# Will this change to a Trainium2 kernel pass its check?

The kernel runs 3 model parts in a row (sana, mpt1b, qwenmoe) on the 8 cores of one Trainium2 chip. It is written with Tile and Bass and kept as a source tree under src/, which a build step joins into one file. The check builds it, runs it in the instruction-level simulator with the race detector on, and compares the outputs with a reference. The source before the change passes.

## The change

~~~diff
--- a/src/common/consts.py
+++ b/src/common/consts.py
@@ -15,18 +15,19 @@
     "eps": ("keep", 832, (P, 4), F32),
     "vecs": ("keep", 864, (ROWS, P), BF),
     "smask": ("keep", 1120, (P, 132), BF),
+    "delta": ("keep", 17504, (P, 16, 16), BF),
+    "pick": ("keep", 18016, (P, 16), BF),
+    "tables": ("work", 27808, (P, 532), F32),
 }
 EPS = (1e-5, 1e-6, -0.5)
 def tables(k):
-    heads = np.arange(P) // 32
-    same = heads[:, None] == heads[None, :]
-    mask = np.concatenate([same, heads[:, None] == np.arange(4)[None, :]], axis=1)
-    k.table["eye"] = k.nc.inline_tensor(np.eye(P, dtype=np.float32), name="eye")
-    k.table["smask"] = k.nc.inline_tensor(mask.astype(np.float32), name="smask")
+    heads, one = np.arange(P) // 32, np.eye(16)
+    same = np.concatenate([heads[:, None] == heads[None, :], heads[:, None] == np.arange(4)[None, :]], axis=1)
+    columns = [np.eye(P), same, np.tile(one.reshape(1, -1), (P, 1)), np.tile(one, (8, 1))]
+    k.table["tables"] = k.nc.inline_tensor(np.concatenate(columns, axis=1).astype(np.float32), name="tables")
 def load(k):
     nc, b = k.nc, k.buf
-    nc.gpsimd.dma_start(out=b["ident"][:], in_=k.table["eye"][:, :]).then_inc(k.sem("ident"), 16)
-    nc.gpsimd.dma_start(out=b["smask"][:], in_=k.table["smask"][:, :]).then_inc(k.sem("smask"), 16)
+    nc.scalar.dma_start(out=b["tables"][:], in_=k.table["tables"][:, :]).then_inc(k.sem("tables"), 16)
     nc.vector.memset(b["vecs"][:], 0.0).then_inc(k.sem("const"), 1)
     nc.vector.memset(b["ones"][:], 1.0).then_inc(k.sem("const"), 1)
     for i, e in enumerate(EPS):
@@ -40,9 +41,17 @@
             parts.append((b["vecs"][row + whole : row + whole + 1, 0 : length % P], source[whole * P : length].unsqueeze(0)))
         for out, in_ in parts:
             nc.scalar.dma_start(out=out, in_=in_).then_inc(k.sem("vecs"), 16)
+def cast_tables(k):
+    nc, b = k.nc, k.buf
+    nc.vector.wait_ge(k.sem("tables"), 16)
+    at = 0
+    for name, width in (("ident", P), ("smask", 132), ("delta", 256), ("pick", 16)):
+        out = b[name][:].rearrange("p a c -> p (a c)") if name == "delta" else b[name][:]
+        nc.vector.tensor_copy(out, b["tables"][:, at : at + width]).then_inc(k.sem("cast"), 1)
+        at += width
 def turn_vectors(k):
     nc, b = k.nc, k.buf
-    nc.tensor.wait_ge(k.sem("ident"), 16)
+    nc.tensor.wait_ge(k.sem("cast"), 1)
     nc.tensor.wait_ge(k.sem("vecs"), 16 * VECTOR_PARTS)
     bank = k.bank[SIDE][:].bitcast(BF)
     flip(nc, bank, [b["vecs"][:, :]], b["ident"]).then_inc(k.full[SIDE], 1)
--- a/src/common/pe.py
+++ b/src/common/pe.py
@@ -7,4 +7,7 @@
         rows, w = block.shape[0], block.shape[1]
         last = nc.tensor.transpose(bank[0:w, j * pitch : j * pitch + rows], block, ident[0:rows, 0:rows])
     return last
+def warm(k, n):
+    for _ in range(n):
+        k.nc.tensor.matmul(k.bank[7][:, 0:128], k.buf["ident"][:], k.buf["ident"][:], start=True, stop=True)
 
--- a/src/common/section.py
+++ b/src/common/section.py
@@ -6,12 +6,14 @@
             self.used = (*self.used, name)
         return super().__getitem__(name)
 @contextmanager
-def section(k, name):
+def section(k, name, apart=()):
     end = k.sem("done." + name)
     k.buf.used = ()
     done = {(end, 1): []}
     with k.tc.tile_critical(name=name, done=done):
         yield
         k.nc.gpsimd.nop().then_inc(end, 1)
-        done[(end, 1)] += [k.buf[n][:] for n in k.buf.used]
+        done[(end, 1)] += [k.buf[n][:] for n in k.buf.used if n not in apart]
+        for n in apart:
+            done[(k.sem("done." + n), 1)] = [k.buf[n][:]]
 
--- a/src/mpt1b/ln_in.py
+++ b/src/mpt1b/ln_in.py
@@ -6,10 +6,9 @@
 OTHER = ((range(0, 5), True), (range(5, 10), True), (range(10, 16), False))
 NORM = ln_rows.RowNorm("mln", 512, 0, LN_IN, (FIRST, OTHER, OTHER), DIM, G_A, None)
 def _rows(k, i):
-    return k.buf["y0"][:, i + 1].rearrange("p r c -> p (r c)")[:, 0:DIM]
+    return k.buf[f"y0_{i + 1}"][:].rearrange("p r c -> p (r c)")[:, 0:DIM]
 def keep_residual(k, i):
-    rows = k.buf["y0"][:, i + 1].rearrange("p r c -> p (r c)")
-    k.nc.sync.wait_ge(arrival(k, "y0", i + 1), 16)
+    rows = k.buf[f"y0_{i + 1}"][:].rearrange("p r c -> p (r c)")
     k.nc.sync.dma_start(out=k.buf["m.res"][:, i, :], in_=rows[:, bass.ds(k.core * COLS, COLS)]).then_inc(k.sem(f"m.res{i}"), 16)
 def measure(k, i):
     k.nc.vector.wait_ge(arrival(k, "y0", i + 1), 16)
@@ -21,4 +20,8 @@
     ln_rows.normalize(k, NORM, i, _rows(k, i), k.buf["m.z"][:, i % 2, :])
 def turn(k, i):
     ln_rows.turn(k, NORM, i, k.buf["m.z"][:, i % 2, :], k.buf["m.h"][:, i])
+def wait_read(k, engine):
+    engine.wait_ge(k.sem("mln_z"), 3)
+    for i in range(3):
+        engine.wait_ge(k.sem(f"m.res{i}"), 16)
 
--- a/src/qwenmoe/attend.py
+++ b/src/qwenmoe/attend.py
@@ -10,10 +10,9 @@
     nc.tensor.wait_ge(k.free[4 + m % 3], m // 3)
     blocks = [b["q.qb"][:, HEAD * h : HEAD * (h + 1)] for h in range(2)]
     flip(nc, bank, blocks, b["ident"], pitch=TOKENS).then_inc(k.full[4 + m % 3], 1)
-    nc.vector.wait_ge(k.sem("delta"), 16)
     nc.vector.wait_ge(k.full[4 + m % 3], m // 3 + 1)
     queries = bank[:, 0:32].rearrange("p (h b) -> p h b", h=2).unsqueeze(3).to_broadcast([P, 2, TOKENS, TOKENS])
-    own = b["q.delta"][:].unsqueeze(1).to_broadcast([P, 2, TOKENS, TOKENS])
+    own = b["delta"][:].unsqueeze(1).to_broadcast([P, 2, TOKENS, TOKENS])
     nc.vector.tensor_tensor(b["q.qm"][:], queries, own, op=ALU.mult).then_inc(k.free[4 + m % 3], 1)
 def score(k):
     nc, b, v, m = k.nc, k.buf, k.sem("att_v"), F_QUERY
@@ -60,7 +59,7 @@
     flip(nc, bank, blocks, b["ident"], pitch=TOKENS).then_inc(k.full[4 + m % 3], 1)
     nc.vector.wait_ge(k.full[4 + m % 3], m // 3 + 1)
     probs = bank[:, 0:64].rearrange("p (g b) -> p g b", g=4).unsqueeze(3).to_broadcast([P, 4, TOKENS, TOKENS])
-    own = b["q.delta"][:].unsqueeze(1).to_broadcast([P, 4, TOKENS, TOKENS])
+    own = b["delta"][:].unsqueeze(1).to_broadcast([P, 4, TOKENS, TOKENS])
     nc.vector.tensor_tensor(b["q.pm"][:], probs, own, op=ALU.mult).then_inc(k.free[4 + m % 3], 1)
 def mix(k):
     nc, b, m, n = k.nc, k.buf, F_PROBS, MIX
--- a/src/qwenmoe/keys.py
+++ b/src/qwenmoe/keys.py
@@ -1,16 +1,7 @@
-import numpy as np
 from src.common.kit import BF, P
 from src.common.pe import flip
 from src.common.stream import filled
-from src.qwenmoe.config import KEYS, TOKENS
-def table(k):
-    one = np.eye(TOKENS, dtype=np.float32)
-    k.table["delta"] = k.nc.inline_tensor(one.reshape(1, -1), name="delta")
-    k.table["pick"] = k.nc.inline_tensor(np.tile(one, (8, 1)), name="pick")
-def load(k):
-    source = k.table["delta"][:, :].to_broadcast([P, TOKENS * TOKENS])
-    k.nc.gpsimd.dma_start(out=k.buf["q.delta"][:].rearrange("p b m -> p (b m)"), in_=source).then_inc(k.sem("delta"), 16)
-    k.nc.gpsimd.dma_start(out=k.buf["q.pick"][:], in_=k.table["pick"][:, :]).then_inc(k.sem("pick"), 16)
+from src.qwenmoe.config import KEYS
 def turn(k, g):
     nc = k.nc
     m, slot = KEYS[g], f"q.K{g // 4}"
--- a/src/qwenmoe/plan.py
+++ b/src/qwenmoe/plan.py
@@ -1,7 +1,7 @@
 from src.common.kit import BF, F32, P
 from src.common.stream import TAIL, narrow
 from src.mpt1b import config as mpt
-from src.qwenmoe.config import CHUNKS, COLS, EXTRA, PAST, QK, ROWS, TOKENS
+from src.qwenmoe.config import CHUNKS, COLS, EXTRA, PAST, QK, ROWS, TOKENS, V
 from src.sana import config as sana
 CORE = ("core_a", "core_b", "hbm")
 SHARDS = {
@@ -10,8 +10,6 @@
     "qwenmoe_k_past": (None, CORE, None, None), "qwenmoe_v_past": (None, CORE, None, None),
 }
 EARLY_BUFFERS = {
-    "q.delta": ("keep", 17504, (P, TOKENS, TOKENS), BF),
-    "q.pick": ("keep", 18016, (P, TOKENS), BF),
     "q.xr": ("ring", TAIL, (TOKENS, 8, COLS), BF),
     "q.xs": ("ring", TAIL + 4096, (ROWS, COLS), BF),
 }
@@ -60,9 +58,9 @@
 def loads(k):
     i, square = k.ins, (CHUNKS, COLS)
     keys = _cache_loads(k, "k", (narrow(0), narrow(1)), (sana.KV + 6, sana.KV + 7))
-    places = {"q": (narrow(10), mpt.V[2]), "k": (narrow(11), mpt.OUT[2]), "v": (("work", 0), mpt.ATTEND[2] + 1)}
+    places = {"q": (("c", 0), None), "k": (("c", 8192), None), "v": (narrow(10), mpt.V[2])}
     first = [(f"q.w{n}", at, square, _chunks(i[f"qwenmoe_w_{n}"][:, :]), after) for n, (at, after) in places.items()]
-    values = _cache_loads(k, "v", (("c", 0), ("c", 8192)), (None, None))
-    last = [("q.wo", narrow(10), square, _chunks(i["qwenmoe_w_o"][:, :]), QK)]
+    values = _cache_loads(k, "v", (("c", 0), ("c", 8192)), (QK, QK))
+    last = [("q.wo", narrow(10), square, _chunks(i["qwenmoe_w_o"][:, :]), V)]
     return keys, first, values + last
 
--- a/src/qwenmoe/rows.py
+++ b/src/qwenmoe/rows.py
@@ -12,7 +12,6 @@
     gather_tokens(k, k.buf["q.parts"][:], k.buf["m.part"][1:ROWS:2, 0, :], arrival(k, "qpart", 0))
 def add_up(k):
     nc, b = k.nc, k.buf
-    nc.tensor.wait_ge(k.sem("pick"), 16)
     nc.tensor.wait_ge(arrival(k, "qx", 0), 16)
     nc.tensor.wait_ge(arrival(k, "qpart", 0), 16)
     residual = b["q.xr"][:].rearrange("t r c -> t (r c)")
@@ -20,7 +19,7 @@
         n, cols = SUM + c, slice(512 * c, 512 * (c + 1))
         acc = k.bank[n % 4][0:TOKENS, :]
         nc.tensor.wait_ge(k.free[n % 4], n // 4)
-        nc.tensor.matmul(acc, b["q.pick"][:], b["q.parts"][:, cols], start=True, stop=False)
+        nc.tensor.matmul(acc, b["pick"][:], b["q.parts"][:, cols], start=True, stop=False)
         nc.tensor.matmul(acc, b["ident"][0:TOKENS, 0:TOKENS], residual[:, cols], start=False, stop=True).then_inc(k.full[n % 4], 1)
         engine, copy = (nc.scalar, nc.scalar.copy) if c % 2 else (nc.vector, nc.vector.tensor_copy)
         engine.wait_ge(k.full[n % 4], n // 4 + 1)
--- a/src/sana/down.py
+++ b/src/sana/down.py
@@ -11,5 +11,9 @@
     nc.vector.wait_ge(k.full[n % 4], n // 4 + 1)
     nc.vector.tensor_tensor(b["ys"][:, t, :], acc, b["x1"][:, t, :], op=ALU.add).then_inc(k.free[n % 4], 1)
     nc.gpsimd.wait_ge(k.free[n % 4], n // 4 + 1)
-    gather_rows(k, b["y0"][:, t], b["ys"][:, t, :], arrival(k, "y0", t))
+    gather_rows(k, b[f"y0_{t}"][:], b["ys"][:, t, :], arrival(k, "y0", t))
+def gathered(k):
+    for t in DOWN_ORDER:
+        k.nc.sync.wait_ge(arrival(k, "y0", t), 16)
+        k.nc.sync.nop().then_inc(k.sem(f"done.y0_{t}"), 1)
 
--- a/src/sana/ln_in.py
+++ b/src/sana/ln_in.py
@@ -6,8 +6,8 @@
 OTHER = ((range(0, 5), True), (range(5, 10), True), (range(10, 18), False))
 NORM = ln_rows.RowNorm("ln", 448, 0, LN_IN, (FIRST, OTHER, OTHER, OTHER), DIM, G_A, B_A)
 def load(k, t):
-    rows = k.ins["sana_x"][t * P : (t + 1) * P, :]
-    k.nc.sync.dma_start(out=k.buf["x"][:, t, :], in_=rows).then_inc(k.sem(f"x{t}"), 16)
+    queue, rows = k.nc.sync if t >= 2 else k.nc.scalar, k.ins["sana_x"][t * P : (t + 1) * P, :]
+    queue.dma_start(out=k.buf["x"][:, t, :], in_=rows).then_inc(k.sem(f"x{t}"), 16)
 def measure(k, t):
     k.nc.vector.wait_ge(k.sem(f"x{t}"), 16)
     ln_rows.measure(k, NORM, t, k.buf["x"][:, t, :])
--- a/src/sana/mix.py
+++ b/src/sana/mix.py
@@ -1,5 +1,6 @@
 from src.common.arena import SIDE
-from src.common.kit import ALU, BF, P
+from src.common.exchange import arrival
+from src.common.kit import ALU, P
 from src.common.outbox import post, turn_out
 from src.sana.config import F_MIX, F_QUERY, GROUPS, MIX, STATE
 def attend(k, t):
@@ -36,4 +37,7 @@
     nc.scalar.copy(b["mixR"][:, t, :], bank[0:32, 256:384]).then_inc(k.free[4 + m % 3], 1)
     nc.gpsimd.wait_ge(k.free[4 + m % 3], m // 3 + 1)
     post(k, b["mixT"], b["mixO"], b["mixR"], "mix", t)
+def wait_gathered(k, engine):
+    for t in range(4):
+        engine.wait_ge(arrival(k, "mix", t), 32)
 
--- a/src/sana/plan.py
+++ b/src/sana/plan.py
@@ -13,7 +13,7 @@
     "mixT": ("b", 0, (P, TILES, CHUNKS, P), BF),
     "h2T": ("a", 0, (P, TILES, CHUNKS, P), BF),
     "hidT": ("b", 0, (P, TILES, CHUNKS, P), BF),
-    "y0": ("c", 0, (P, TILES, 8, COLS), BF),
+    **{f"y0_{t}": ("c", 4480 * t, (P, 8, COLS), BF) for t in range(TILES)},
     "brow": ("keep", 1408, (1, BROW), BF),
     "xres": ("keep", 4832, (P, TILES, COLS), BF),
     "x1": ("keep", 7072, (P, TILES, COLS), F32),
--- a/src/sana/state.py
+++ b/src/sana/state.py
@@ -15,7 +15,7 @@
                 rhs = b["vt"][:, t, cols] if right is None else right
                 last = nc.tensor.matmul(out, b["kt"][:, t, cols], rhs, start=t == 0, stop=t == TILES - 1)
     last.then_inc(k.full[SIDE], 1)
-    nc.vector.wait_ge(k.sem("smask"), 16)
+    nc.vector.wait_ge(k.sem("cast"), 4)
     nc.vector.wait_ge(k.full[SIDE], STATE + 1)
     for g, w in GROUPS:
         state, ksum = bank[0:w, 129 * g : 129 * g + w], bank[0:w, 129 * g + 128 : 129 * g + 129]
--- a/src/sana/up.py
+++ b/src/sana/up.py
@@ -26,4 +26,7 @@
     nc.vector.tensor_copy(b["hidR"][0:24, t, :], bank[0:24, 256:384]).then_inc(k.free[4 + m % 3], 1)
     nc.gpsimd.wait_ge(k.free[4 + m % 3], m // 3 + 1)
     post(k, b["hidT"], b["hidO"], b["hidR"], "hid", t)
+def wait_input(k, engine):
+    for t in range(4):
+        engine.wait_ge(arrival(k, "h2", t), 32)
 
--- a/src/schedule.py
+++ b/src/schedule.py
@@ -1,5 +1,5 @@
 from contextlib import ExitStack
-from src.common import acts, consts, exchange, stream
+from src.common import acts, consts, exchange, pe, stream
 from src.common.arena import open_arena, place
 from src.common.kit import Kit, P
 from src.common.section import section
@@ -27,27 +27,35 @@
         open_arena(stack, k)
         consts.tables(k)
         alibi.table(k)
-        keys.table(k)
         for buffers in (consts.BUFFERS, plan.BUFFERS, m_plan.BUFFERS, m_plan.MLP_BUFFERS, q_plan.EARLY_BUFFERS, q_plan.BUFFERS):
             place(k, buffers)
         first = plan.loads(k)
         m_first, m_ups, m_downs = m_plan.loads(k)
         q_keys, q_first, q_last = q_plan.loads(k)
         stream.place_loads(k, [*first, *m_first, *q_keys, *m_ups, *m_downs, *q_first, *q_last])
-        with section(k, "rows"):
+        tiles = [f"y0_{t}" for t in range(4)]
+        with section(k, "sana", apart=tiles):
             sana_loads(k, [*first, *m_first])
             sana_attention(k)
+            mix.wait_gathered(k, k.nc.sync)
+            stream.issue(k, q_keys[0:1])
             sana_mlp(k)
+            up.wait_input(k, k.nc.sync)
+            stream.issue(k, q_keys[1:2])
+            down.gathered(k)
+        for t in (1, 2, 3, 0):
+            store_rows(k, 0, t, k.buf[tiles[t]])
+        with section(k, "mpt"):
             for i in range(3):
                 m_ln_in.keep_residual(k, i)
-            stream.issue(k, [*q_keys, *m_ups, *m_downs[0:2]])
+            stream.issue(k, [*m_ups, *m_downs[0:2]])
+            m_ln_in.wait_read(k, k.nc.sync)
+            stream.issue(k, q_first[0:2])
             mpt_attention(k)
             m_up.wait_input(k, k.nc.sync)
-            stream.issue(k, [*m_downs[2:4], *q_first])
+            stream.issue(k, [*m_downs[2:4], *q_first[2:3]])
         with section(k, "mlp"):
             mpt_mlp(k)
-        for t in range(4):
-            store_rows(k, 0, t, k.buf["y0"][:, t])
         with section(k, "tokens"):
             qwen_scores(k, q_last)
         store_rows(k, 1, 0, k.buf["m.y1_0"])
@@ -62,26 +70,28 @@
     ln_in.load(k, 1)
     k.core = k.nc.sync.partition_id()
     k.head0 = plan.first_column(k.nc.sync, k.core)
-    stream.issue(k, loads[0:2])
+    stream.issue(k, loads[0:1])
     project.load_head_rows(k)
-    ln_in.load(k, 2)
-    ln_in.load(k, 3)
+    stream.issue(k, loads[1:2])
+    consts.load(k)
+    for t in (2, 3):
+        ln_in.load(k, t)
     stream.issue(k, loads[2:3])
     out.load(k)
     stream.issue(k, loads[3:])
-    consts.load(k)
     project.load_column_rows(k)
     alibi.load(k)
-    keys.load(k)
 def sana_attention(k):
     acts.use(k, acts.LOG_EXP)
     state.clear(k)
     ln_mid.clear(k)
     up.clear(k)
     ln_in.measure(k, 0)
+    consts.cast_tables(k)
     ln_in.normalize(k, 0)
     ln_in.measure(k, 1)
     consts.turn_vectors(k)
+    pe.warm(k, 40)
     ln_in.turn(k, 0)
     for t in range(4):
         project.keys(k, t)
@@ -145,11 +155,12 @@
     m_ln_in.turn(k, 0)
     for i in range(3):
         qkv.keys(k, i)
+        if i < 2:
+            m_ln_in.measure(k, i + 1)
+            m_ln_in.normalize(k, i + 1)
         if i:
             attend.score(k, i - 1)
         if i < 2:
-            m_ln_in.measure(k, i + 1)
-            m_ln_in.normalize(k, i + 1)
             m_ln_in.turn(k, i + 1)
         else:
             attend.mix(k, 0)
@@ -177,8 +188,6 @@
         keys.turn(k, g)
     for m in keys.KEYS[5:]:
         k.nc.gpsimd.wait_ge(k.free[4 + m % 3], m // 3 + 1)
-    for t in range(4):
-        k.nc.gpsimd.wait_ge(exchange.arrival(k, "y0", t), 16)
 def mpt_mlp(k):
     acts.use(k, acts.GELU)
     q_project.load(k)
~~~

## Review

The diff moves the table loads, splits y0 into four tiles and splits one section into two. The first question, from the hunks in src/schedule.py: in what order do the sections, loads and engine steps stand around these changes?

~~~text
$ cat -n src/schedule.py | sed -n '20,99p'
20	from src.sana import down, ln_in, ln_mid, mix, out, plan, project, state, up
21	SENDS = (1 + 4 * 8) + (3 * 5 + 1) + 4
22	def store_rows(k, out, t, name):
23	    k.nc.sync.dma_start(out=k.outs[out][t * P : (t + 1) * P, :], in_=name.rearrange("p r c -> p (r c)"))
24	def run(tc, ins, outs):
25	    with ExitStack() as stack:
26	        k = Kit(tc, ins, outs)
27	        open_arena(stack, k)
28	        consts.tables(k)
29	        alibi.table(k)
30	        keys.table(k)
31	        for buffers in (consts.BUFFERS, plan.BUFFERS, m_plan.BUFFERS, m_plan.MLP_BUFFERS, q_plan.EARLY_BUFFERS, q_plan.BUFFERS):
32	            place(k, buffers)
33	        first = plan.loads(k)
34	        m_first, m_ups, m_downs = m_plan.loads(k)
35	        q_keys, q_first, q_last = q_plan.loads(k)
36	        stream.place_loads(k, [*first, *m_first, *q_keys, *m_ups, *m_downs, *q_first, *q_last])
37	        with section(k, "rows"):
38	            sana_loads(k, [*first, *m_first])
39	            sana_attention(k)
40	            sana_mlp(k)
41	            for i in range(3):
42	                m_ln_in.keep_residual(k, i)
43	            stream.issue(k, [*q_keys, *m_ups, *m_downs[0:2]])
44	            mpt_attention(k)
45	            m_up.wait_input(k, k.nc.sync)
46	            stream.issue(k, [*m_downs[2:4], *q_first])
47	        with section(k, "mlp"):
48	            mpt_mlp(k)
49	        for t in range(4):
50	            store_rows(k, 0, t, k.buf["y0"][:, t])
51	        with section(k, "tokens"):
52	            qwen_scores(k, q_last)
53	        store_rows(k, 1, 0, k.buf["m.y1_0"])
54	        with section(k, "decode"):
55	            qwen_mix(k)
56	        for i in (1, 2):
57	            store_rows(k, 1, i, k.buf[f"m.y1_{i}"])
58	        k.nc.sync.dma_start(out=outs[2][:, :], in_=k.buf["q.y2"][:].rearrange("t r c -> t (r c)"))
59	def sana_loads(k, loads):
60	    exchange.open_doors(k)
61	    ln_in.load(k, 0)
62	    ln_in.load(k, 1)
63	    k.core = k.nc.sync.partition_id()
64	    k.head0 = plan.first_column(k.nc.sync, k.core)
65	    stream.issue(k, loads[0:2])
66	    project.load_head_rows(k)
67	    ln_in.load(k, 2)
68	    ln_in.load(k, 3)
69	    stream.issue(k, loads[2:3])
70	    out.load(k)
71	    stream.issue(k, loads[3:])
72	    consts.load(k)
73	    project.load_column_rows(k)
74	    alibi.load(k)
75	    keys.load(k)
76	def sana_attention(k):
77	    acts.use(k, acts.LOG_EXP)
78	    state.clear(k)
79	    ln_mid.clear(k)
80	    up.clear(k)
81	    ln_in.measure(k, 0)
82	    ln_in.normalize(k, 0)
83	    ln_in.measure(k, 1)
84	    consts.turn_vectors(k)
85	    ln_in.turn(k, 0)
86	    for t in range(4):
87	        project.keys(k, t)
88	        if t < 3:
89	            ln_in.normalize(k, t + 1)
90	            ln_in.turn(k, t + 1)
91	        if t < 2:
92	            ln_in.measure(k, t + 2)
93	        project.values(k, t)
94	    k.nc.gpsimd.wait_ge(k.sem("door"), 16)
95	    project.query(k, 0)
96	    state.gather(k)
97	    project.query(k, 1)
98	    project.turn_query(k, 0)
99	    mix.attend(k, 0)
~~~

The order is shown: consts.load stands at schedule.py:72 and keys.load at 75; section rows covers sana and mpt_attention, and section mlp covers mpt_mlp, both before the y0 stores. From the import of src.common.arena in src/sana/mix.py of the diff: how are buffers and banks placed, and how large is each region for the new work entry at 27808?

~~~text
$ cat -n src/common/arena.py | sed -n '1,60p'
1	from concourse import mybir
2	from src.common.kit import F32, P
3	BASE = 16_512
4	REGIONS = {"ring": 103_680, "a": 18_432, "b": 18_432, "c": 17_920, "keep": 18_432, "work": 35_904}
5	ACC, FLIP, SIDE = (0, 1, 2, 3), (4, 5, 6), 7
6	def start_of(region):
7	    names = list(REGIONS)
8	    return BASE + sum(REGIONS[n] for n in names[: names.index(region)])
9	def open_arena(stack, k):
10	    nc = k.nc
11	    assert nc.sbuf_base <= BASE, nc.sbuf_base
12	    slab = nc.sbuf_tensor("arena", [P, BASE + sum(REGIONS.values()) - nc.sbuf_base], mybir.dt.uint8)
13	    stack.enter_context(slab)
14	    for b in range(8):
15	        k.buf[f"bank{b}"] = stack.enter_context(nc.psum_tensor(f"bank{b}", [P, 512], F32))
16	    k.full = [k.sem(f"full{b}") for b in range(8)]
17	    k.free = [k.sem(f"free{b}") for b in range(8)]
18	def place(k, buffers):
19	    for name, (region, offset, shape, dtype) in buffers.items():
20	        size = dtype_size(dtype)
21	        for n in shape[1:]:
22	            size *= n
23	        assert offset % 32 == 0 and offset + size <= REGIONS[region], (name, offset, size)
24	        k.buf[name] = k.nc.alloc_sbuf_tensor_at(name, list(shape), dtype, offset=start_of(region) + offset)
25	def dtype_size(dtype):
26	    return 4 if dtype == F32 else 2
~~~

From the hunks in src/common/consts.py: what do vecs, its reader turn_vectors, the other keep entries and the const counts look like around the new cast_tables?

~~~text
$ cat -n src/common/consts.py | sed -n '1,60p'
1	import numpy as np
2	from src.common.arena import SIDE
3	from src.common.kit import BF, F32, P
4	from src.common.pe import flip
5	VECTORS = (
6	    ("sana_g_a", 0, 2240), ("sana_b_a", 18, 2240), ("sana_g_m", 36, 280), ("sana_b_m", 39, 280),
7	    ("mpt1b_g_a", 42, 2048), ("mpt1b_g_m", 58, 256), ("qwenmoe_g_a", 60, 2048),
8	)
9	ROWS = 76
10	VECTOR_PARTS = 11
11	BUFFERS = {
12	    "ident": ("keep", 0, (P, P), BF),
13	    "ones": ("keep", 256, (P, P), BF),
14	    "cols": ("keep", 512, (P, 80), F32),
15	    "eps": ("keep", 832, (P, 4), F32),
16	    "vecs": ("keep", 864, (ROWS, P), BF),
17	    "smask": ("keep", 1120, (P, 132), BF),
18	}
19	EPS = (1e-5, 1e-6, -0.5)
20	def tables(k):
21	    heads = np.arange(P) // 32
22	    same = heads[:, None] == heads[None, :]
23	    mask = np.concatenate([same, heads[:, None] == np.arange(4)[None, :]], axis=1)
24	    k.table["eye"] = k.nc.inline_tensor(np.eye(P, dtype=np.float32), name="eye")
25	    k.table["smask"] = k.nc.inline_tensor(mask.astype(np.float32), name="smask")
26	def load(k):
27	    nc, b = k.nc, k.buf
28	    nc.gpsimd.dma_start(out=b["ident"][:], in_=k.table["eye"][:, :]).then_inc(k.sem("ident"), 16)
29	    nc.gpsimd.dma_start(out=b["smask"][:], in_=k.table["smask"][:, :]).then_inc(k.sem("smask"), 16)
30	    nc.vector.memset(b["vecs"][:], 0.0).then_inc(k.sem("const"), 1)
31	    nc.vector.memset(b["ones"][:], 1.0).then_inc(k.sem("const"), 1)
32	    for i, e in enumerate(EPS):
33	        last = nc.vector.memset(b["eps"][:, i : i + 1], e)
34	    last.then_inc(k.sem("const"), 1)
35	    nc.scalar.wait_ge(k.sem("const"), 1)
36	    for name, row, length in VECTORS:
37	        whole, source = length // P, k.ins[name]
38	        parts = [(b["vecs"][row : row + whole, :], source[0 : whole * P].rearrange("(k p) -> k p", p=P))]
39	        if length % P:
40	            parts.append((b["vecs"][row + whole : row + whole + 1, 0 : length % P], source[whole * P : length].unsqueeze(0)))
41	        for out, in_ in parts:
42	            nc.scalar.dma_start(out=out, in_=in_).then_inc(k.sem("vecs"), 16)
43	def turn_vectors(k):
44	    nc, b = k.nc, k.buf
45	    nc.tensor.wait_ge(k.sem("ident"), 16)
46	    nc.tensor.wait_ge(k.sem("vecs"), 16 * VECTOR_PARTS)
47	    bank = k.bank[SIDE][:].bitcast(BF)
48	    flip(nc, bank, [b["vecs"][:, :]], b["ident"]).then_inc(k.full[SIDE], 1)
49	    nc.vector.wait_ge(k.full[SIDE], 1)
50	    nc.vector.tensor_copy(b["cols"][:, 0:ROWS], bank[:, 0:ROWS]).then_inc(k.free[SIDE], 1)
~~~

arena.py:4-5 gives SIDE as bank 7 and work as 35904 bytes, so tables (27808 + 532*4 = 29936) fits. consts.py:47-50 flips into bank 7 and the vector engine reads columns 0 to 75. Hazards: warm may overwrite bank 7 before that read; tables may share work bytes; renamed semaphores may keep old waiters; queue order may block. Which src lines touch SIDE, bank 7 or the renamed semaphores?

~~~text
$ grep -rnE 'SIDE|bank\[7\]|full\[7\]|free\[7\]|sem\("(ident|smask|pick|delta|cast|tables|const|vecs)"\)|q\.delta|q\.pick' src
src/mpt1b/down.py:1:from src.common.arena import SIDE
src/mpt1b/down.py:34:    total = k.bank[SIDE][:, 0:COLS]
src/mpt1b/down.py:36:    nc.tensor.wait_ge(k.free[SIDE], REDUCE + i)
src/mpt1b/down.py:37:    chain(nc, total, [(b["ident"][:, :], b["m.got"][:, i % 2, r, :]) for r in range(8)]).then_inc(k.full[SIDE], 1)
src/mpt1b/down.py:38:    nc.vector.wait_ge(k.full[SIDE], REDUCE + i + 1)
src/mpt1b/down.py:39:    nc.vector.tensor_tensor(b["m.ys"][:, i, :], total, b["m.x1"][:, i, :], op=ALU.add).then_inc(k.free[SIDE], 1)
src/mpt1b/down.py:40:    nc.gpsimd.wait_ge(k.free[SIDE], REDUCE + i + 1)
src/mpt1b/config.py:12:TURN, REDUCE, SIDE_END = 2, 5, 8
src/mpt1b/attend.py:1:from src.common.arena import SIDE
src/mpt1b/attend.py:9:    nc.tensor.wait_ge(k.free[SIDE], TURN + i + 1)
src/mpt1b/qkv.py:2:from src.common.arena import SIDE
src/mpt1b/qkv.py:16:        nc.scalar.wait_ge(k.full[SIDE], TURN + i - 1)
src/mpt1b/qkv.py:34:    nc.tensor.wait_ge(k.free[SIDE], TURN + i)
src/mpt1b/qkv.py:35:    bank = k.bank[SIDE][:].bitcast(BF)
src/mpt1b/qkv.py:36:    flip(nc, bank, [b["m.qk"][:, i % 2, P * g : P * (g + 1)] for g in range(4)], b["ident"]).then_inc(k.full[SIDE], 1)
src/mpt1b/qkv.py:37:    nc.vector.wait_ge(k.full[SIDE], TURN + i + 1)
src/mpt1b/qkv.py:39:    nc.vector.tensor_copy(out, bank[:, 0:512].rearrange("p (g f) -> p g f", g=4)).then_inc(k.free[SIDE], 1)
src/qwenmoe/project.py:1:from src.common.arena import SIDE
src/qwenmoe/project.py:16:    k.nc.sync.wait_ge(k.free[SIDE], REDUCE + 1)
src/qwenmoe/rows.py:15:    nc.tensor.wait_ge(k.sem("pick"), 16)
src/qwenmoe/rows.py:23:        nc.tensor.matmul(acc, b["q.pick"][:], b["q.parts"][:, cols], start=True, stop=False)
src/qwenmoe/plan.py:13:    "q.delta": ("keep", 17504, (P, TOKENS, TOKENS), BF),
src/qwenmoe/plan.py:14:    "q.pick": ("keep", 18016, (P, TOKENS), BF),
src/qwenmoe/attend.py:13:    nc.vector.wait_ge(k.sem("delta"), 16)
src/qwenmoe/attend.py:16:    own = b["q.delta"][:].unsqueeze(1).to_broadcast([P, 2, TOKENS, TOKENS])
src/qwenmoe/attend.py:63:    own = b["q.delta"][:].unsqueeze(1).to_broadcast([P, 4, TOKENS, TOKENS])
src/qwenmoe/keys.py:12:    k.nc.gpsimd.dma_start(out=k.buf["q.delta"][:].rearrange("p b m -> p (b m)"), in_=source).then_inc(k.sem("delta"), 16)
src/qwenmoe/keys.py:13:    k.nc.gpsimd.dma_start(out=k.buf["q.pick"][:], in_=k.table["pick"][:, :]).then_inc(k.sem("pick"), 16)
src/sana/mix.py:1:from src.common.arena import SIDE
src/sana/mix.py:9:        nc.tensor.wait_ge(k.free[SIDE], STATE + 1)
src/sana/config.py:12:STATE, SIDE_END = 1, 2
src/sana/project.py:31:        nc.tensor.wait_ge(k.sem("const"), 2)
src/sana/state.py:1:from src.common.arena import SIDE
src/sana/state.py:7:    nc, b, bank = k.nc, k.buf, k.bank[SIDE]
src/sana/state.py:10:    nc.tensor.wait_ge(k.free[SIDE], STATE)
src/sana/state.py:17:    last.then_inc(k.full[SIDE], 1)
src/sana/state.py:18:    nc.vector.wait_ge(k.sem("smask"), 16)
src/sana/state.py:19:    nc.vector.wait_ge(k.full[SIDE], STATE + 1)
src/sana/state.py:24:    last.then_inc(k.free[SIDE], 1)
src/sana/ln_in.py:2:from src.common.arena import SIDE
(56 lines in all)
~~~

From the placement check at arena.py:19-24, which tests alignment and the region limit but no overlap: which src entries lie in the work, c and keep regions near tables at 27808, the y0 tiles and delta at 17504?

~~~text
$ grep -rnE '\("(work|c|keep)", ?[^)]|y0' src
src/mpt1b/plan.py:14:    "m.res": ("keep", 4832, (P, TILES, COLS), BF),
src/mpt1b/plan.py:15:    "m.x1": ("keep", 7072, (P, TILES, COLS), F32),
src/mpt1b/plan.py:16:    "m.alibi": ("keep", 13120, (P, 2, 384), F32),
src/mpt1b/plan.py:17:    "m.slope": ("keep", 16192, (P, 2), BF),
src/mpt1b/plan.py:18:    "m.neg": ("keep", 17472, (P, 2), F32),
src/mpt1b/plan.py:19:    "mmidst": ("keep", 16224, (P, TILES, 1, 6), F32),
src/mpt1b/plan.py:20:    "mmidgot": ("keep", 16320, (P, TILES, 8, 6), F32),
src/mpt1b/plan.py:21:    "mlnst": ("keep", 16896, (P, TILES, 4, 6), F32),
src/mpt1b/plan.py:22:    "mlnmv": ("keep", 17184, (P, TILES, 2), F32),
src/mpt1b/plan.py:23:    "mlntmp": ("keep", 17216, (P, TILES), F32),
src/mpt1b/plan.py:24:    "mlnr": ("keep", 17248, (P, TILES), F32),
src/mpt1b/plan.py:25:    "mmidmv": ("keep", 17280, (P, TILES, 2), F32),
src/mpt1b/plan.py:26:    "mmidtmp": ("keep", 17312, (P, TILES), F32),
src/mpt1b/plan.py:27:    "mmidr": ("keep", 17344, (P, TILES), F32),
src/mpt1b/plan.py:28:    "m.max": ("keep", 17376, (P, 6), F32),
src/mpt1b/plan.py:29:    "m.sum": ("keep", 17408, (P, 6), F32),
src/mpt1b/plan.py:30:    "m.inv": ("keep", 17440, (P, 6), F32),
src/mpt1b/plan.py:31:    "m.qkT": ("work", 0, (P, 4, TILES * P), BF),
src/mpt1b/plan.py:32:    "m.v": ("work", 3072, (P, TILES, COLS), BF),
src/mpt1b/plan.py:33:    "m.s": ("work", 4608, (P, 2, 384), F32),
src/mpt1b/plan.py:34:    "m.p": ("work", 7680, (P, 2, 384), BF),
src/mpt1b/plan.py:35:    "m.pT": ("work", 9216, (P, 2, 384), BF),
src/mpt1b/plan.py:36:    "m.mixO": ("work", 10976, (P, TILES, COLS), BF),
src/mpt1b/plan.py:37:    "m.zs": ("work", 14048, (P, 2, COLS), BF),
src/mpt1b/plan.py:38:    "m.h2O": ("work", 15200, (P, TILES, COLS), BF),
src/mpt1b/plan.py:39:    "m.z": ("work", 24736, (P, 2, DIM), BF),
src/mpt1b/plan.py:40:    "m.gap": ("work", 24736, (P, 2, 384), F32),
src/mpt1b/plan.py:41:    "m.qk": ("work", 32928, (P, 2, 512), BF),
src/mpt1b/plan.py:45:    "m.got": ("work", 24736, (P, 2, 8, COLS), BF),
src/mpt1b/plan.py:48:    "m.ys": ("work", 12512, (P, TILES, COLS), BF),
src/mpt1b/plan.py:49:    "m.hid": ("work", 32928, (P, 2, 512), BF),
src/mpt1b/plan.py:50:    "m.hidT": ("work", 16736, (P, TILES, 8, P), BF),
src/mpt1b/ln_in.py:9:    return k.buf["y0"][:, i + 1].rearrange("p r c -> p (r c)")[:, 0:DIM]
src/mpt1b/ln_in.py:11:    rows = k.buf["y0"][:, i + 1].rearrange("p r c -> p (r c)")
src/mpt1b/ln_in.py:12:    k.nc.sync.wait_ge(arrival(k, "y0", i + 1), 16)
src/mpt1b/ln_in.py:15:    k.nc.vector.wait_ge(arrival(k, "y0", i + 1), 16)
src/qwenmoe/plan.py:13:    "q.delta": ("keep", 17504, (P, TOKENS, TOKENS), BF),
src/qwenmoe/plan.py:14:    "q.pick": ("keep", 18016, (P, TOKENS), BF),
src/qwenmoe/plan.py:20:    "q.rows": ("work", 8192, (TOKENS, 2048), BF),
src/qwenmoe/plan.py:23:    "q.qk": ("keep", 1408, (TOKENS, 4, 2, 64), F32),
(103 lines in all)
~~~

From the section hunk and store_rows at schedule.py:22-23: where do the semaphores and banks come from?

~~~text
$ grep -rnE 'def sem|self\.bank|bank =|def arrival|"done|class |clear_sem|sem_clear|m\.res|mln_z' src
src/mpt1b/plan.py:14:    "m.res": ("keep", 4832, (P, TILES, COLS), BF),
src/mpt1b/ln_in.py:13:    k.nc.sync.dma_start(out=k.buf["m.res"][:, i, :], in_=rows[:, bass.ds(k.core * COLS, COLS)]).then_inc(k.sem(f"m.res{i}"), 16)
src/mpt1b/up.py:26:    bank = k.bank[4 + m % 3][:].bitcast(BF)
src/mpt1b/attend.py:41:        bank = k.bank[4 + m % 3][:].bitcast(BF)
src/mpt1b/qkv.py:35:    bank = k.bank[SIDE][:].bitcast(BF)
src/mpt1b/out.py:15:    nc.vector.wait_ge(k.sem(f"m.res{i}"), 16)
src/mpt1b/out.py:17:    nc.vector.tensor_tensor(b["m.x1"][:, i, :], acc, b["m.res"][:, i, :], op=ALU.add).then_inc(k.free[n % 4], 1)
src/qwenmoe/rows.py:39:    bank = k.bank[4 + m % 3][:].bitcast(BF)
src/qwenmoe/attend.py:8:    bank = k.bank[4 + m % 3][:].bitcast(BF)
src/qwenmoe/attend.py:56:    bank = k.bank[4 + m % 3][:].bitcast(BF)
src/qwenmoe/attend.py:87:    bank = k.bank[4 + m % 3][:].bitcast(BF)
src/qwenmoe/keys.py:17:    bank = k.bank[4 + m % 3][:].bitcast(BF)
src/sana/mix.py:33:    bank = turn_out(k, m, b["ms"][:, t % 2, :], (128, 128, 32))
src/sana/project.py:60:    bank = k.bank[4 + m % 3][:].bitcast(BF)
src/sana/state.py:7:    nc, b, bank = k.nc, k.buf, k.bank[SIDE]
src/sana/up.py:23:    bank = turn_out(k, m, b["hs"][:, t % 2, :], BLOCKS)
src/common/section.py:2:class Named(dict):
src/common/section.py:10:    end = k.sem("done." + name)
src/common/kit.py:10:class Kit:
src/common/kit.py:20:    def sem(self, name):
src/common/kit.py:24:class _Banks:
src/common/ln_rows.py:6:class RowNorm:
src/common/ln_rows.py:35:        bank = k.bank[4 + m % 3][:].bitcast(BF)
src/common/consts.py:47:    bank = k.bank[SIDE][:].bitcast(BF)
src/common/exchange.py:4:def arrival(k, what, t):
src/common/ln_cols.py:8:class ColumnNorm:
src/common/ln_cols.py:43:    bank = turn_out(k, m, z[:, i % 2, :], s.blocks)
src/common/outbox.py:5:    bank = k.bank[4 + m % 3][:].bitcast(BF)
src/build.py:43:class Module:
src/build.py:112:            self.edit(n.lineno, line.index(n.name.encode(), line.index(b"class " if isinstance(n, ast.ClassDef) else b"def ", n.col_offset) + 4), n.name, self.prefix + n.name)
~~~

The grep shows sana/state.py:10 waits free[SIDE] for STATE and consts.py:48-50 holds no tensor wait after the flip. m.gap ends at 24736 + 2*384*4 = 27808, where tables starts. The list was cut, so from the y0 hunk in sana/plan.py: which sana tiles lie in work above 27808, in c and in keep near 17504?

~~~text
$ cat -n src/sana/plan.py | sed -n '1,75p'
1	import concourse.bass as bass
2	from src.common.kit import BF, F32, P
3	from src.common.stream import wide
4	from src.sana.config import BROW, CHUNKS, COLS, DIM, HEAD_COLS, REPEATED, TILES
5	CORE = ("core_a", "core_b", "hbm")
6	SHARDS = {
7	    "sana_w_o": (None, CORE), "sana_b_o": (CORE,), "sana_g_m": (CORE,), "sana_b_m": (CORE,),
8	    "sana_w_mup": (None, CORE), "sana_b_mup": (CORE,), "sana_w_mdown": (None, CORE), "sana_b_mdown": (CORE,),
9	}
10	BUFFERS = {
11	    "x": ("c", 0, (P, TILES, DIM), BF),
12	    "h": ("a", 0, (P, TILES, CHUNKS, P), BF),
13	    "mixT": ("b", 0, (P, TILES, CHUNKS, P), BF),
14	    "h2T": ("a", 0, (P, TILES, CHUNKS, P), BF),
15	    "hidT": ("b", 0, (P, TILES, CHUNKS, P), BF),
16	    "y0": ("c", 0, (P, TILES, 8, COLS), BF),
17	    "brow": ("keep", 1408, (1, BROW), BF),
18	    "xres": ("keep", 4832, (P, TILES, COLS), BF),
19	    "x1": ("keep", 7072, (P, TILES, COLS), F32),
20	    "lnst": ("keep", 11552, (P, TILES, 5, 6), F32),
21	    "lnmv": ("keep", 12032, (P, TILES, 2), F32),
22	    "lntmp": ("keep", 12064, (P, TILES), F32),
23	    "lnr": ("keep", 12096, (P, TILES), F32),
24	    "midst": ("keep", 12128, (P, TILES, 1, 6), F32),
25	    "midgot": ("keep", 12224, (P, TILES, 8, 6), F32),
26	    "midmv": ("keep", 12992, (P, TILES, 2), F32),
27	    "midtmp": ("keep", 13024, (P, TILES), F32),
28	    "midr": ("keep", 13056, (P, TILES), F32),
29	    "kt": ("work", 0, (P, TILES, HEAD_COLS), BF),
30	    "vt": ("work", 2304, (P, TILES, HEAD_COLS), BF),
31	    "qs": ("work", 4608, (P, 2, HEAD_COLS), BF),
32	    "qT": ("work", 5760, (P, 3, TILES * P), BF),
33	    "saug": ("work", 8832, (P, 3, 132), BF),
34	    "den": ("work", 9632, (P, 2, 3, 4), F32),
35	    "rec": ("work", 9728, (P, 2, 3, 4), F32),
36	    "ms": ("work", 9824, (P, 2, HEAD_COLS), BF),
37	    "mixO": ("work", 10976, (P, TILES, 256), BF),
38	    "mixR": ("work", 13024, (32, TILES, P), BF),
39	    "zs": ("work", 14048, (P, 2, HEAD_COLS), BF),
40	    "h2O": ("work", 15200, (P, TILES, 256), BF),
41	    "h2R": ("work", 17248, (32, TILES, P), BF),
42	    "hs": ("work", 18272, (P, 2, HEAD_COLS), BF),
43	    "hidO": ("work", 19424, (P, TILES, 256), BF),
44	    "hidR": ("work", 21472, (32, TILES, P), BF),
45	    "ys": ("work", 22496, (P, TILES, COLS), BF),
46	}
47	def first_column(engine, core):
48	    first = core * HEAD_COLS - ((core + 1) >> 3) * REPEATED
49	    return engine.snap(first.with_bounds(min_val=0, max_val=DIM - HEAD_COLS))
50	def _heads(k, source):
51	    def parts(slot):
52	        cols = bass.ds(k.head0, HEAD_COLS)
53	        rows = source[0:2176, cols].rearrange("(k p) c -> p k c", p=P)
54	        return [(slot[:, 0:17, :], rows), (slot[0:64, 17, :], source[2176:DIM, cols])]
55	    return parts
56	def _by_core(source, rows):
57	    per = source[0 : rows * (DIM // rows)].rearrange("(r f) c -> r f c", f=rows)
58	    n = DIM // rows
59	    def parts(slot):
60	        out = [(slot[:, g : 2 * n : 2, :], per[:, P * g : P * (g + 1), :].rearrange("r p c -> p r c")) for g in range(2)]
61	        for r in range(7):
62	            rest = source[rows * r + 256 : rows * r + 288, :].rearrange("(h p) c -> p h c", h=2)
63	            out.append((slot[16 * r : 16 * r + 16, 16:18, :], rest))
64	        if rows == COLS:
65	            out.append((slot[112:128, 16, :], source[2216:2232, :]))
66	            out.append((slot[112:120, 17, :], source[2232:2240, :]))
67	        else:
68	            first = 7 * rows - REPEATED
69	            out.append((slot[REPEATED:P, 14, :], source[first + REPEATED : first + P, :]))
70	            out.append((slot[:, 15, :], source[first + P : first + 256, :]))
71	            out.append((slot[112:128, 16:18, :], source[first + 256 : first + 288, :].rearrange("(h p) c -> p h c", h=2)))
72	        return out
73	    return parts
74	def loads(k):
75	    i = k.ins
~~~

From k.bank and k.sem in the diff, whose definitions the grep placed at kit.py:10-24: what memory does k.bank[7] name and is any ordering added by it?

~~~text
$ cat -n src/common/kit.py | sed -n '1,45p'
1	from concourse import mybir
2	from src.common.section import Named
3	BF = mybir.dt.bfloat16
4	F32 = mybir.dt.float32
5	ALU = mybir.AluOpType
6	ACT = mybir.ActivationFunctionType
7	AX = mybir.AxisListType
8	P = 128
9	CORES = 8
10	class Kit:
11	    def __init__(self, tc, ins, outs):
12	        self.tc, self.nc = tc, tc.nc
13	        self.ins, self.outs = ins, outs
14	        self.buf = Named()
15	        self.table = {}
16	        self.sems = {}
17	    @property
18	    def bank(self):
19	        return _Banks(self.buf)
20	    def sem(self, name):
21	        if name not in self.sems:
22	            self.sems[name] = self.tc.alloc_semaphore(name)
23	        return self.sems[name]
24	class _Banks:
25	    def __init__(self, buf):
26	        self.buf = buf
27	    def __getitem__(self, b):
28	        return self.buf[f"bank{b}"]
~~~

From stream.issue and stream.place_loads in the diff: how are loads placed and how does issue use the after counts, since q_first now takes new places and after counts?

~~~text
$ cat -n src/common/stream.py | sed -n '1,70p'
1	from src.common.arena import start_of
2	from src.common.kit import BF, P
3	WIDE, NARROW = 10_368, 8_192
4	TAIL = 12 * NARROW
5	def wide(j):
6	    return ("ring", WIDE * j)
7	def narrow(j):
8	    return ("ring", NARROW * j)
9	def place_loads(k, loads):
10	    for name, (region, offset), shape, _, _ in loads:
11	        k.buf[name] = k.nc.alloc_sbuf_tensor_at(name, [P, *shape], BF, offset=start_of(region) + offset)
12	def filled(k, name):
13	    return k.sem(f"filled.{name}")
14	def issue(k, loads):
15	    sp = k.nc.sync
16	    for name, _, _, parts, after in loads:
17	        if after is not None:
18	            sp.wait_ge(k.full[after % 4], after // 4 + 1)
19	        for slot_part, source in parts(k.buf[name]):
20	            sp.dma_start(out=slot_part, in_=source).then_inc(filled(k, name), 16)
~~~

From the hunk in src/qwenmoe/plan.py: which full-count waits and places belong to q.wk, q.wq, q.wv and q.wo in the old source?

~~~text
$ cat -n src/qwenmoe/plan.py | sed -n '11,70p'
11	}
12	EARLY_BUFFERS = {
13	    "q.delta": ("keep", 17504, (P, TOKENS, TOKENS), BF),
14	    "q.pick": ("keep", 18016, (P, TOKENS), BF),
15	    "q.xr": ("ring", TAIL, (TOKENS, 8, COLS), BF),
16	    "q.xs": ("ring", TAIL + 4096, (ROWS, COLS), BF),
17	}
18	BUFFERS = {
19	    "q.parts": ("b", 12288, (P, 2048), BF),
20	    "q.rows": ("work", 8192, (TOKENS, 2048), BF),
21	    "q.sq": ("ring", TAIL, (TOKENS, 2048), BF),
22	    "q.h": ("ring", TAIL + 4608, (P, CHUNKS, TOKENS), BF),
23	    "q.qk": ("keep", 1408, (TOKENS, 4, 2, 64), F32),
24	    "q.v": ("keep", 3456, (TOKENS, COLS), F32),
25	    "q.c": ("keep", 4832, (TOKENS, 4, 2, 64), F32),
26	    "q.s": ("work", 10240, (TOKENS, 4, 2, 64), F32),
27	    "q.rot": ("work", 8192, (TOKENS, 4, 2, 64), F32),
28	    "q.qb": ("keep", 11552, (TOKENS, COLS), BF),
29	    "q.qm": ("work", 22880, (P, 2, TOKENS, TOKENS), BF),
30	    "q.sc": ("a", 12288, (TOKENS, 2, EXTRA), F32),
31	    "q.p": ("a", 14368, (TOKENS, 2, EXTRA), F32),
32	    "q.pb": ("a", 16448, (TOKENS, 2, PAST), BF),
33	    "q.res": ("keep", 12064, (TOKENS, COLS), BF),
34	    "q.ss": ("keep", 12576, (TOKENS, 1), F32),
35	    "q.ms": ("keep", 12608, (TOKENS, 1), F32),
36	    "q.root": ("keep", 12640, (TOKENS, 1), F32),
37	    "q.top": ("keep", 12672, (TOKENS, 2), F32),
38	    "q.sum": ("keep", 12704, (TOKENS, 2), F32),
39	    "q.inv": ("keep", 12736, (TOKENS, 2), F32),
40	    "q.pn": ("keep", 12768, (TOKENS, 2), F32),
41	    "q.bias": ("b", 16384, (TOKENS, 3 * COLS), BF),
42	    "q.cos": ("b", 17920, (TOKENS, 64), BF),
43	    "q.sin": ("b", 18048, (TOKENS, 64), BF),
44	    "q.prod": ("keep", 15168, (TOKENS, 2, 128), F32),
45	    "q.pm": ("work", 0, (P, 4, TOKENS, TOKENS), BF),
46	    "q.mx": ("work", 2048, (TOKENS, COLS), BF),
47	    "q.mixO": ("work", 2560, (P, 32), BF),
48	    "q.ys": ("work", 3136, (TOKENS, COLS), BF),
49	    "q.y2": ("work", 3648, (TOKENS, 8, COLS), BF),
50	    "q.mixT": ("keep", 10144, (P, 8, 32), BF),
51	}
52	def _chunks(source):
53	    return lambda slot: [(slot[:, :, :], source.rearrange("(c p) n -> p c n", p=P))]
54	def _cache(source):
55	    return lambda slot: [(slot[:, :, :], source.rearrange("b h (p s) e -> p (b h) (s e)", p=P))]
56	def _cache_loads(k, which, places, after):
57	    past = k.ins[f"qwenmoe_{which}_past"]
58	    name = which.upper()
59	    return [(f"q.{name}{j}", places[j], (16, 256), _cache(past[8 * j : 8 * j + 8]), after[j]) for j in range(2)]
60	def loads(k):
61	    i, square = k.ins, (CHUNKS, COLS)
62	    keys = _cache_loads(k, "k", (narrow(0), narrow(1)), (sana.KV + 6, sana.KV + 7))
63	    places = {"q": (narrow(10), mpt.V[2]), "k": (narrow(11), mpt.OUT[2]), "v": (("work", 0), mpt.ATTEND[2] + 1)}
64	    first = [(f"q.w{n}", at, square, _chunks(i[f"qwenmoe_w_{n}"][:, :]), after) for n, (at, after) in places.items()]
65	    values = _cache_loads(k, "v", (("c", 0), ("c", 8192)), (None, None))
66	    last = [("q.wo", narrow(10), square, _chunks(i["qwenmoe_w_o"][:, :]), QK)]
67	    return keys, first, values + last
~~~

kit.py:24-28 gives k.bank[7] as the plain PSUM tensor with no ordering added. No sana work entry in plan.py:29-45 starts above ys at 22496. From the import of SIDE at sana/ln_in.py:2: does this file wait for or use bank 7, and where is the normalized row written?

~~~text
$ cat -n src/sana/ln_in.py | sed -n '1,40p'
1	from src.common import ln_rows
2	from src.common.arena import SIDE
3	from src.common.kit import P
4	from src.sana.config import B_A, DIM, G_A, LN_IN
5	FIRST = ((range(0, 6), False), (range(6, 12), True), (range(12, 18), False))
6	OTHER = ((range(0, 5), True), (range(5, 10), True), (range(10, 18), False))
7	NORM = ln_rows.RowNorm("ln", 448, 0, LN_IN, (FIRST, OTHER, OTHER, OTHER), DIM, G_A, B_A)
8	def load(k, t):
9	    rows = k.ins["sana_x"][t * P : (t + 1) * P, :]
10	    k.nc.sync.dma_start(out=k.buf["x"][:, t, :], in_=rows).then_inc(k.sem(f"x{t}"), 16)
11	def measure(k, t):
12	    k.nc.vector.wait_ge(k.sem(f"x{t}"), 16)
13	    ln_rows.measure(k, NORM, t, k.buf["x"][:, t, :])
14	def normalize(k, t):
15	    ln_rows.normalize(k, NORM, t, k.buf["x"][:, t, :], k.buf["x"][:, t, :])
16	def turn(k, t):
17	    if t == 0:
18	        for engine in (k.nc.scalar, k.nc.vector):
19	            engine.wait_ge(k.free[SIDE], 1)
20	    ln_rows.turn(k, NORM, t, k.buf["x"][:, t, :], k.buf["h"][:, t])
~~~

From warm in the diff against the read at consts.py:50: do the docs describe how the race detector treats PSUM accesses by two engines, or any implicit order between them?

~~~text
$ grep -rnE '[Rr]ace.{0,80}(PSUM|psum|detect)|(PSUM|psum).{0,80}[Rr]ace|race_detect' docs
(library or docs, not printed)
~~~

sana/ln_in.py:17-19 makes scalar and vector wait for free[SIDE], not tensor; line 15 normalizes each row tile in place in x. The docs grep pointed to memories/02-psum.md line 206: unordered accesses by two engines to one PSUM bank and quadrant are reported as a conflict. Does the check report such a pair on bank 7, tensor writing while vector reads?

## Verdict

1. The change adds pe.warm(k, 40) right after consts.turn_vectors. Each of its matmuls writes k.bank[7][:, 0:128] and waits for nothing.
2. SIDE is 7 (arena.py:5), and kit.py:24-28 adds no ordering. consts.py:47-48 flips vecs into that bank and increments full[SIDE]; vector waits for it and copies columns 0 to 75 to cols, then increments free[SIDE] (consts.py:49-50).
3. Before, the printed tensor write to bank 7 that follows is guarded by the wait on free[SIDE] at STATE = 1 (state.py:10, sana/config.py:12). Now warm comes first. The waits at sana/ln_in.py:17-19 are on scalar and vector, and follow warm. The tensor write and the vector read are unordered: a data race, and the bytes copied to cols are likely overwritten as well.
4. tables lies at work 27808 to 29936, inside 35904; m.gap ends at 27808 and ys starts at 22496 with no printed sana work tile above it. m.z overlaps it later; its order against the casts was not read to the end.
5. ident, smask, delta and pick waiters: the cast counts 1 and 4 replace ident and smask. The waits for delta and pick are dropped; vector casts them itself, and the tensor reader of pick comes much later, likely ordered, open.
6. Open: q.wq and q.wk now lie over y0 bytes in c, where wait_read waits for mln_z and m.res; their order against the stores; section order under Tile; new load waits. These weigh less than step 3.

Forecast: data race.

## The check

~~~text
tile_stack_sana_mpt1b_qwenmoe.py: 42 modules, 1610 lines
E   concourse.bass_interp.WorkerRaceCondition: Worker process crashed during simulation: 1 (exit code 1), 2 (exit code 1), 3 (exit code 1), 4 (exit code 1), 5 (exit code 1), 6 (exit code 1), 7 (exit code 1), 8 (exit code 1)
E   Worker 1 raised bass_rust.PsumBankConflict: PSUM bank conflict (core 0): DVE READ(bank7) and the earlier PE WRITE(bank7) both use PSUM bank 7, partitions 0-31, and nothing orders them: the earlier instruction is PE instruction #41 and engine DVE is only synchronized with PE instructions through #1. Two engines may not access one 2048-byte PSUM bank within the same 32-partition quadrant at the same time, reads included and whether or not their bytes overlap (here partitions 0-127 on PE and 0-127 on DVE): the bank is one single-ported RAM per partition and the hardware does not arbitrate. On trn2 the NEFF runs to completion and NRT reports TRAINIUM_NC_ERROR_TYPE_PSUM_COLLISION (NRT_EXEC_COMPLETED_WITH_ERR, code 1004), a colliding read can return corrupted data and a colliding Activation or DVE write is mostly dropped; measured for every pairing of a PE write, an Activation read or write and a DVE read or write in one block, clean across quadrants and across banks. Order the two with a semaphore wait, or put them on different banks. (neuron-cc's scheduler fences such pairs, in a pas
E   Prior Instruction I-399 :  PE Matmult out=[dt.float32@bank7_set:[[512, 128], [1, 128]]] in=[dt.bfloat16@timed_kernel/ident_94_set:[[128, 128], [1, 128]], dt.bfloat16@timed_kernel/ident_94_set:[[128, 128], [1, 128]]] start_tensor_calc=True stop_tensor_calc=True tile_size=(128, 128) tile_position=(0, 0)  layer=timed_kernel
E   Current Instruction I-359 : DVE TensorCopy wait:S[full7]>=1 out=[dt.float32@timed_kernel/cols_96_set:[[80, 128], [1, 76]]] in=[dt.bfloat16@bank7_set:[[1024, 128], [1, 76]]]  update:S[free7]++1 layer=timed_kernel
E   Prior WRITE AP: PhysicalAccessPattern(ap=[[512, 128], [1, 128]], offset=0, dtype=dt.float32, dynamic_ap_info=None, memref='bank7', memsetref='bank7_set', shape_register=None, bass_ap=None)
E   Current READ AP: PhysicalAccessPattern(ap=[[1024, 128], [1, 76]], offset=0, dtype=dt.bfloat16, dynamic_ap_info=None, memref='bank7', memsetref='bank7_set', shape_register=None, bass_ap=None)
E   Prior Instruction Traceback:
E     File "test_sim_stack_sana_mpt1b_qwenmoe.py", line 1161, in test_tile_stack_sana_mpt1b_qwenmoe
E       _rtest()
E     File "test_sim_stack_sana_mpt1b_qwenmoe.py", line 867, in test_tile_stack_sana_mpt1b_qwenmoe
E       _ret = tile_stack_sana_mpt1b_qwenmoe_kernel(tc, ins, outs)
E     File "src/main.py:8, in tile_stack_sana_mpt1b_qwenmoe_kernel
E       schedule__run(tc, ins, outs)
E     File "src/schedule.py:39, in schedule__run
E       schedule__sana_attention(k)
E     File "src/schedule.py:94, in schedule__sana_attention
E       common_pe__warm(k, 40)
E     File "src/common/pe.py:12, in common_pe__warm
E       k.nc.tensor.matmul(k.bank[7][:, 0:128], k.buf["ident"][:], k.buf["ident"][:], start=True, stop=True)
E   Current Instruction Traceback:
E     File "test_sim_stack_sana_mpt1b_qwenmoe.py", line 1161, in test_tile_stack_sana_mpt1b_qwenmoe
E       _rtest()
E     File "test_sim_stack_sana_mpt1b_qwenmoe.py", line 867, in test_tile_stack_sana_mpt1b_qwenmoe
E       _ret = tile_stack_sana_mpt1b_qwenmoe_kernel(tc, ins, outs)
E     File "src/main.py:8, in tile_stack_sana_mpt1b_qwenmoe_kernel
E       schedule__run(tc, ins, outs)
E     File "src/schedule.py:39, in schedule__run
E       schedule__sana_attention(k)
E     File "src/schedule.py:93, in schedule__sana_attention
E       common_consts__turn_vectors(k)
E     File "src/common/consts.py:59, in common_consts__turn_vectors
E       nc.vector.tensor_copy(b["cols"][:, 0:common_consts__ROWS], bank[:, 0:common_consts__ROWS]).then_inc(k.free[common_arena__SIDE], 1)
E   (The other workers' errors are in this exception's `raised`, and on stderr.)
1 failed
~~~

## Finding the cause

The check reported the pair on bank 7: PE Matmult I-399 from pe.py:12 and DVE TensorCopy I-359 from consts.py:59, with nothing ordering them. Does a tensor wait on free[7] at the start of warm order the pair, and does the rest of the changed kernel then pass?

The message names PSUM bank 7: DVE reads it in the tensor_copy of turn_vectors (src/common/consts.py:59), and a PE matmul of warm (src/common/pe.py:12) writes it, unordered. turn_vectors flips vecs into k.bank[SIDE], SIDE being 7, and increments full[7]; vector waits for full[7] at 1, copies columns 0 to 75 and increments free[7] to 1. The change added pe.warm(k, 40) at src/schedule.py:94, directly after turn_vectors. The tensor engine therefore goes from the flip straight to 40 matmuls into columns 0 to 127 of bank 7, without a wait on free[7]. In the old source, the printed next tensor user of the bank, state.py:10, waits for free[7] at STATE = 1. The added call is what set off the race.

~~~diff
--- a/src/common/pe.py
+++ b/src/common/pe.py
@@ -8,6 +8,7 @@
         last = nc.tensor.transpose(bank[0:w, j * pitch : j * pitch + rows], block, ident[0:rows, 0:rows])
     return last
 def warm(k, n):
+    k.nc.tensor.wait_ge(k.free[7], 1)
     for _ in range(n):
         k.nc.tensor.matmul(k.bank[7][:, 0:128], k.buf["ident"][:], k.buf["ident"][:], start=True, stop=True)
 
~~~

The conflict on bank 7 should go away, since the matmuls start after the copy has incremented free[7] to 1. The vector copy depends on the flip, which precedes the new wait on tensor, so the wait closes no cycle. The check likely passes; the parts left open in the review may still fail.

~~~text
tile_stack_sana_mpt1b_qwenmoe.py: 42 modules, 1611 lines
Relative error of output 0 in the simulator: 2.831e-03
Relative error of output 1 in the simulator: 4.248e-03
Relative error of output 2 in the simulator: 5.190e-03
1 passed
~~~

## Why

In turn_vectors (src/common/consts.py), tensor flips vecs into PSUM bank 7 and increments full[7]; vector waits for that count, copies columns 0 to 75 into cols and increments free[7]. The change calls pe.warm(k, 40) directly afterwards, and its matmuls write columns 0 to 127 of bank 7 without a wait on free[7]. The first run stopped with PsumBankConflict, naming the DVE read and the earlier PE write from src/common/pe.py:12. The run with one added line, a tensor wait for free[7] at 1 at the start of warm, passed, with the rest of the change kept. To carry away: matmuls into bank 7 that nothing ordered against vector's copy out of it failed; a tensor wait for free[7] at 1 before the next write, at src/sana/state.py:10 in the old source and in the patched warm, held.

Read before the verdict: src/schedule.py:20-99, src/common/arena.py:1-60, src/common/consts.py:1-60, src/sana/plan.py:1-75, src/common/kit.py:1-45, src/common/stream.py:1-70, src/qwenmoe/plan.py:11-70, src/sana/ln_in.py:1-40.
